# Will this change to a Trainium2 kernel pass its check?

The kernel runs 3 model parts in a row (internlm, longf, tinymoe) on the 8 cores of one Trainium2 chip. It is written with Tile and Bass and kept as a source tree under src/, which a build step joins into one file. The check builds it, runs it in the instruction-level simulator with the race detector on, and compares the outputs with a reference. The source before the change passes.

## The change

~~~diff
--- a/src/schedule.py
+++ b/src/schedule.py
@@ -63,9 +63,10 @@
         def flip_tokens(j):
             tokens2.keep_rows(k, p, self.one, j)
             tokens2.flip_tokens(k, p, self.one, j)
-        def open_links():
-            arrivals = (p.near_mix_all, *p.near_parts, p.mix_all, p.midT_all, p.parts)
-            self.connect([t[:] for t in arrivals] + [p.y_rows[:, :]], 7, "rows")
+        def near_links():
+            self.connect([t[:] for t in (p.near_mix_all, *p.near_parts)], 3, "near")
+        def own_links():
+            self.connect([t[:] for t in (p.mix_all, p.midT_all, p.parts)] + [p.y_rows[:, :]], 4, "own")
         group = attention2.near_group()
         tile = attention2.tile_group
         near_steps = (
@@ -97,7 +98,7 @@
             "X": flip_tokens,
             "P": lambda j: qkv2.project(k, p, j),
             "H": lambda j: qkv2.flip_heads(k, p, j),
-            "Q": open_links,
+            "Q": lambda n: (near_links, own_links, self.output_links)[n](),
             "q": lambda: self.load(loads2.head_loads(k, p, self.pool_core)),
             "b": lambda: self.load(loads2.bias_loads(k, p, self.core)),
             "r": lambda: self.load(loads2.row_loads(k, p)),
@@ -112,6 +113,8 @@
             "u": lambda f: own.lift(k, p, f),
             "d": lambda s: own.lower(k, p, s),
         }
+    def output_links(self):
+        self.connect([self.three.parts[:], self.three.y_all[:]], 2, "output")
     def tinymoe(self):
         k, p = self.k, self.three
         rows = self.two.near_y[:]
@@ -126,7 +129,6 @@
             experts3.lower(k, p, x, hidden[x], self.sums)
         def last():
             output3.partial(k, p, self.sums, rows)
-            self.connect([p.parts[:], p.y_all[:]], 2)
             output3.reduce(k, self.link, p)
         token_steps = (
             lambda: tokens3.flip_tokens(k, p, rows),
--- a/src/score.py
+++ b/src/score.py
@@ -7,15 +7,15 @@
 V3 K4 g0 g1 S4 O2 O3 T4 V4 N
 """
 CROSSING = """
-O0 X0 P0 H0 X1 P1 H1 g2 g3 w0
+O0 X0 P0 H0 X1 P1 H1 O4 Q0 w0
 """
 LONGF = """
-X2 x1 Y0@1 U1@1 P2 H2 a0 n0 O4 Q M B a1 a2 t0 v0 w1
-x2 Y1@2 E2@2 n1 t1 v1 X3 P3 H3
-n2 n3 n4 n5 w2 t2 v2 w3 t3 v3 W o0
-n6 o1 o2 U2 U3 Y2 U4 U0
+X2 x1 Y0@1 U1@1 P2 H2 a0 n0 g2 g3 M B a1 a2 t0 v0
+n1 x2 Y1@2 E2@2 w1 t1 v1
+n2 n3 n4 n5 Q1 X3 P3 H3 w2 w3 t2 v2 t3 v3 W o0
+n6 o1 U2 U3 Y2 U4 U0
 """
 TINYMOE = """
-m0 m1 L0 m2 A0 L1 D0 A1 E3 Y3 u0 u1 u2 d0 d1 d2 d3 d4 d5 o3 L2 D1 A2 o4 E4 Y4 D2 L3 A3 L4 D3 A4 D4 Z
+m0 m1 L0 m2 A0 o2 L1 D0 A1 E3 Y3 u0 u1 u2 d0 d1 d2 d3 d4 d5 o3 D1 L2 A2 o4 E4 Y4 D2 L3 Q2 A3 L4 D3 A4 D4 Z
 """
 
~~~

## Review

The diff splits the connect of open_links into two (near, own), takes the output connect out of last() into a step of its own, and moves several score steps. This read of src/schedule.py is to find what connect does with its second argument and its name, and how score tokens are played.

~~~text
$ cat -n src/schedule.py | sed -n '1,80p'
1	import re
2	from contextlib import ExitStack
3	from src import score
4	from src.common.exchange import exchange
5	from src.common.program import Program
6	from src.internlm import attention as attention1
7	from src.internlm import loads as loads1
8	from src.internlm import output as output1
9	from src.internlm import qkv as qkv1
10	from src.internlm import tokens as tokens1
11	from src.internlm.config import STEPS as STEPS1
12	from src.internlm.config import TILES as TILES1
13	from src.internlm.plan import Plan as Plan1
14	from src.longf import attention as attention2
15	from src.longf import loads as loads2
16	from src.longf import near, own
17	from src.longf import qkv as qkv2
18	from src.longf import tokens as tokens2
19	from src.longf.plan import Plan as Plan2
20	from src.tinymoe import experts as experts3
21	from src.tinymoe import loads as loads3
22	from src.tinymoe import output as output3
23	from src.tinymoe import tokens as tokens3
24	from src.tinymoe.plan import Plan as Plan3
25	QUARTER = STEPS1 // 4
26	class Schedule:
27	    def __init__(self, k):
28	        self.k, self.core, self.pool_core = k, k.nc.sync.partition_id(), k.nc.gpsimd.partition_id()
29	        self.one, self.two, self.three = Plan1(k), Plan2(k), Plan3(k)
30	        self.links = ExitStack()
31	        self.link = self.mark = None
32	        self.steps = self.internlm() | self.longf() | self.tinymoe()
33	    def connect(self, outs, sends, stream=None):
34	        self.links.close()
35	        self.link = self.links.enter_context(exchange(self.k.tc, outs, sends, stream))
36	    def play(self, words):
37	        for word in words.split():
38	            name, numbers, mark = re.fullmatch(r"([A-Za-z])(\d*)(?:@(\d+))?", word).groups()
39	            self.mark = mark and int(mark)
40	            self.steps[name](*map(int, numbers))
41	    def load(self, loads):
42	        self.k.stream.load(loads, self.mark)
43	    def begin(self):
44	        self.load(loads1.first_loads(self.k, self.one))
45	        self.connect([t[:] for t in self.one.mix_all + self.one.y_all], 2 * TILES1)
46	    def internlm(self):
47	        k, p = self.k, self.one
48	        return {
49	            "I": lambda: self.load(loads1.output_loads(k, p)),
50	            "R": lambda i: tokens1.statistics(k, p, i, self.pool_core),
51	            "F": lambda i: tokens1.flip_tokens(k, p, i),
52	            "G": lambda c: tokens1.fold_gain(k, p, c),
53	            "J": lambda i, q: qkv1.project(k, p, i, range(q * QUARTER, (q + 1) * QUARTER)),
54	            "K": lambda i: qkv1.flip_heads(k, p, i),
55	            "S": lambda i: attention1.weigh(k, p, i),
56	            "T": lambda i: attention1.flip_weights(k, p, i),
57	            "V": lambda i: attention1.mix_values(k, self.link, p, i),
58	            "O": lambda i: output1.project_out(k, self.link, p, i),
59	            "U": lambda i: output1.store_output(k, p, i),
60	        }
61	    def longf(self):
62	        k, p = self.k, self.two
63	        def flip_tokens(j):
64	            tokens2.keep_rows(k, p, self.one, j)
65	            tokens2.flip_tokens(k, p, self.one, j)
66	        def open_links():
67	            arrivals = (p.near_mix_all, *p.near_parts, p.mix_all, p.midT_all, p.parts)
68	            self.connect([t[:] for t in arrivals] + [p.y_rows[:, :]], 7, "rows")
69	        group = attention2.near_group()
70	        tile = attention2.tile_group
71	        near_steps = (
72	            lambda: near.begin_projection(k, p, self.one),
73	            lambda: near.end_projection(k, p),
74	            lambda: near.flip_mid(k, p),
75	            lambda: near.lift(k, p),
76	            lambda: near.begin_lower(k, p),
77	            lambda: near.lower(k, self.link, p),
78	            lambda: near.finish(k, p),
79	        )
80	        near_attention = (
~~~

Those lines show that connect closes the current link and enters exchange with outs, sends and stream; play runs words in order. This read of the rest of src/schedule.py is to find which step each letter plays and which steps send on the link.

~~~text
$ cat -n src/schedule.py | sed -n '80,159p'
80	        near_attention = (
81	            lambda: attention2.weigh(k, p, group),
82	            lambda: attention2.flip_weights(k, p, group),
83	            lambda: (attention2.mix_values(k, p, group, p.near_mix[:]), attention2.gather_near(self.link, p)),
84	        )
85	        own_steps = (
86	            lambda: attention2.scatter_own(self.link, p),
87	            lambda: own.project(k, p),
88	            lambda: own.gather_mid(k, self.link, p),
89	            lambda: own.scatter_parts(self.link, p),
90	            lambda: (own.finish(k, self.link, p), own.store_output(k, p)),
91	        )
92	        return {
93	            "x": lambda n: k.marks.mark(n),
94	            "C": lambda: k.consts.late(),
95	            "N": lambda: near.constants(k, p),
96	            "g": lambda n: near.spread_norm(k, p, n),
97	            "X": flip_tokens,
98	            "P": lambda j: qkv2.project(k, p, j),
99	            "H": lambda j: qkv2.flip_heads(k, p, j),
100	            "Q": open_links,
101	            "q": lambda: self.load(loads2.head_loads(k, p, self.pool_core)),
102	            "b": lambda: self.load(loads2.bias_loads(k, p, self.core)),
103	            "r": lambda: self.load(loads2.row_loads(k, p)),
104	            "B": lambda: self.load(loads2.step_bias_loads(k, p)),
105	            "W": lambda: self.load(loads2.own_loads(k, p, self.core)),
106	            "w": lambda j: attention2.weigh(k, p, tile(j)),
107	            "t": lambda j: attention2.flip_weights(k, p, tile(j)),
108	            "v": lambda j: attention2.mix_values(k, p, tile(j), p.mix[:, j * 128 : (j + 1) * 128]),
109	            "a": lambda n: near_attention[n](),
110	            "n": lambda n: near_steps[n](),
111	            "o": lambda n: own_steps[n](),
112	            "u": lambda f: own.lift(k, p, f),
113	            "d": lambda s: own.lower(k, p, s),
114	        }
115	    def tinymoe(self):
116	        k, p = self.k, self.three
117	        rows = self.two.near_y[:]
118	        sums, hidden = {}, {}
119	        def lift(x):
120	            sums[x] = experts3.lift(k, p, x)
121	        def gate(x):
122	            hidden[x] = experts3.gate(k, p, x, sums[x])
123	        def lower(x):
124	            if x == 0:
125	                self.sums = experts3.output_banks(k)
126	            experts3.lower(k, p, x, hidden[x], self.sums)
127	        def last():
128	            output3.partial(k, p, self.sums, rows)
129	            self.connect([p.parts[:], p.y_all[:]], 2)
130	            output3.reduce(k, self.link, p)
131	        token_steps = (
132	            lambda: tokens3.flip_tokens(k, p, rows),
133	            lambda: tokens3.scales(k, p, rows),
134	            lambda: tokens3.factors(k, p),
135	        )
136	        return {
137	            "M": lambda: self.load(loads3.small_loads(k, p)),
138	            "E": lambda x: self.load(loads3.lift_loads(k, p, x)),
139	            "Y": lambda x: self.load(loads3.lower_loads(k, p, x)),
140	            "m": lambda n: token_steps[n](),
141	            "L": lift,
142	            "A": gate,
143	            "D": lower,
144	            "Z": last,
145	        }
146	def run(tc, ins, outs, stack):
147	    with tc.manual_schedule():
148	        s = Schedule(Program(tc, ins, outs, stack))
149	        s.begin()
150	        for words in (score.INTERNLM, score.CROSSING, score.LONGF, score.TINYMOE):
151	            s.play(words)
152	        s.links.close()
~~~

src/schedule.py gave connect and the steps of each letter. This read of src/common/exchange.py is to find what opening a link does with sends and stream.

~~~text
$ cat -n src/common/exchange.py | sed -n '1,80p'
1	from contextlib import contextmanager
2	from src.common.types import CHIP
3	class Exchange:
4	    def __init__(self, handle):
5	        self.handle, self.used = handle, 0
6	    def _send(self, out, src, **pattern):
7	        sem = self.handle.sems[self.used]
8	        self.used += 1
9	        got = self.handle.remote_dma_broadcast_einops(out, src, remote_sem=sem, **pattern)
10	        self.handle.wait_inc(sem, got, acquire=[out])
11	    def gather(self, out, src, pattern, **sizes):
12	        self._send(out, src, repeat=pattern, sizes=sizes)
13	    def scatter(self, out, src, pattern, **sizes):
14	        self._send(out, src, rearrange=pattern, sizes=sizes)
15	@contextmanager
16	def exchange(tc, outs, sends, stream=None):
17	    with tc.collective(replica_groups=CHIP, shared_outs=outs, sems=sends, stream=stream) as handle:
18	        yield Exchange(handle)
~~~

Exchange takes one semaphore per send from handle.sems and hands it to wait_inc with acquire=[out]; the collective opens with shared_outs, sems and stream. This search is to find which functions in src send on a link, so that 3, 4 and 2 can be counted.

~~~text
$ grep -rnE '\.gather\(|\.scatter\(|link\b' src
src/tinymoe/output.py:12:def reduce(k, link, plan):
src/tinymoe/output.py:13:    link.scatter(plan.parts[:], plan.part[:], "R t (S c) -> S t R c")
src/tinymoe/output.py:16:    link.gather(plan.y_all[:], plan.total[:], "R t c -> S t R c")
src/schedule.py:31:        self.link = self.mark = None
src/schedule.py:35:        self.link = self.links.enter_context(exchange(self.k.tc, outs, sends, stream))
src/schedule.py:57:            "V": lambda i: attention1.mix_values(k, self.link, p, i),
src/schedule.py:58:            "O": lambda i: output1.project_out(k, self.link, p, i),
src/schedule.py:77:            lambda: near.lower(k, self.link, p),
src/schedule.py:83:            lambda: (attention2.mix_values(k, p, group, p.near_mix[:]), attention2.gather_near(self.link, p)),
src/schedule.py:86:            lambda: attention2.scatter_own(self.link, p),
src/schedule.py:88:            lambda: own.gather_mid(k, self.link, p),
src/schedule.py:89:            lambda: own.scatter_parts(self.link, p),
src/schedule.py:90:            lambda: (own.finish(k, self.link, p), own.store_output(k, p)),
src/schedule.py:130:            output3.reduce(k, self.link, p)
src/internlm/output.py:4:def project_out(k, link, plan, i):
src/internlm/output.py:10:    link.gather(plan.y_all[i][:], y[:], "R t c -> S t R c")
src/internlm/attention.py:29:def mix_values(k, link, plan, i):
src/internlm/attention.py:34:    link.gather(plan.mix_all[i][:], mix[:], "R e g t -> S e R g t")
src/longf/near.py:51:def lower(k, link, plan):
src/longf/near.py:56:        link.gather(parts[:], part[:], "R t c -> S t R c")
src/longf/own.py:20:def gather_mid(k, link, plan):
src/longf/own.py:24:    link.gather(plan.midT_all[:], plan.midT[:], "R p s t -> S p R s t")
src/longf/own.py:37:def scatter_parts(link, plan):
src/longf/own.py:38:    link.scatter(plan.parts[:], plan.part[:].rearrange("p r s t -> p r (s t)"), "R p S c -> S p R c")
src/longf/own.py:39:def finish(k, link, plan):
src/longf/own.py:46:    link.gather(plan.y_rows[:, :], plan.y[:], "R (h t) c -> S (R t) (h c)", h=2)
src/longf/attention.py:54:def gather_near(link, plan):
src/longf/attention.py:55:    link.gather(plan.near_mix_all[:], plan.near_mix[:], "R e t -> S e R t")
src/longf/attention.py:56:def scatter_own(link, plan):
src/longf/attention.py:57:    link.scatter(plan.mix_all[:], plan.mix[:], "R e (S t) -> S e R t")
~~~

A look at src/ shows near.lower, gather_near, scatter_own, gather_mid, scatter_parts and finish as senders. This read of src/longf/near.py is to find how many sends near.lower makes, and which tiles the g and n steps use.

~~~text
$ cat -n src/longf/near.py | sed -n '1,80p'
1	from src.common.consts import MASKED, keep
2	from src.common.evac import copy
3	from src.common.norms import add_parts, layer_norm
4	from src.common.pe import chain, cut, flip
5	from src.common.types import ALU, BF16, F32, FN, P
6	from src.longf.config import EPS, HIDDEN_STEPS, NEAR, NEAR_PARTS, NORMS, ROW_DOWN, ROW_NORMS, ROW_O, ROWS, STEPS, WIDTH, WINDOW, WORKERS
7	from src.longf.tokens import rows_of
8	COLUMNS = (slice(0, NEAR_PARTS[0]), slice(NEAR_PARTS[0], WIDTH))
9	BANKS = [NEAR, 2 * NEAR_PARTS[0]]
10	def constants(k, plan):
11	    nc = k.nc
12	    for n, pick in enumerate(plan.picks):
13	        nc.gpsimd.memset(pick[:], 1.0)
14	        keep(nc, pick[:], -2, ALU.is_equal, n * P - 1, 1, 0.0)
15	    nc.gpsimd.memset(plan.near_mask[:], 0.0)
16	    keep(nc, plan.near_mask[:], 1, ALU.is_ge, WINDOW - 1, -2, MASKED)
17	    keep(nc, plan.near_mask[:], -1, ALU.is_ge, WINDOW + 1, 2, MASKED)
18	def wide_chain(k, out, pairs, start, stop, banks=COLUMNS):
19	    for columns in banks:
20	        chain(k.nc, out[:, columns], [(lhsT, rhs[:, columns]) for lhsT, rhs in pairs], start=start, stop=stop)
21	def begin_projection(k, plan, before):
22	    out = plan.near_out = k.near.take("near_out", BANKS, F32)
23	    bias = (k.consts.row(ROW_O, ROWS, NEAR), plan.rows[:])
24	    wide_chain(k, out, [bias, *((pick[:], rows_of(before, n)) for n, pick in enumerate(plan.picks))], True, False)
25	def spread_norm(k, plan, n):
26	    out = k.near.take("spread", [P, BANKS[1]], F32)
27	    wide_chain(k, out, [(k.consts.row(ROW_NORMS + n, ROWS, P), plan.rows[:])], True, True)
28	    copy(k.nc, "act" if n % 2 else "dve", plan.norms[:, n, :], out[:, 0:WIDTH])
29	def norm(k, plan, out, z, which):
30	    gain, bias = (plan.norms[:NEAR, NORMS.index(f"{x}_{which}"), :] for x in "gb")
31	    layer_norm(k.nc, out, z, gain, bias, EPS, plan.scratch.take(), plan.near_wide[:], k.consts.half[:])
32	def end_projection(k, plan):
33	    wide_chain(k, plan.near_out, [(plan.near_mix_all[:, r, :], plan.w_o[:, r, :]) for r in range(WORKERS)], False, True)
34	    norm(k, plan, plan.near_mid[:], plan.near_out[:, 0:WIDTH], "a")
35	def flip_mid(k, plan):
36	    bank = k.flips.take("flip", [P, STEPS, NEAR], BF16)
37	    flip(k.nc, bank, cut(plan.near_mid[:]), k.consts.ident)
38	    copy(k.nc, "dve", plan.near_midT[:], bank[:])
39	def lift(k, plan):
40	    bank = k.sums.take("near_hidden", [P, HIDDEN_STEPS, NEAR], F32)
41	    ones = k.consts.ident[0:HIDDEN_STEPS, 0:HIDDEN_STEPS].unsqueeze(2).to_broadcast([HIDDEN_STEPS, HIDDEN_STEPS, NEAR])
42	    k.nc.tensor.matmul(bank[:], lhsT=plan.b_up[:], rhs=ones, start=True, stop=False)
43	    for f in range(HIDDEN_STEPS):
44	        pairs = [(plan.w_up[:, s, f * P : (f + 1) * P], plan.near_midT[:, s, :]) for s in range(STEPS)]
45	        chain(k.nc, bank[:, f, :], pairs, start=False, stop=f == HIDDEN_STEPS - 1)
46	    k.nc.scalar.activation(plan.near_hidden[:], bank[:], FN.Gelu_apprx_tanh)
47	def begin_lower(k, plan):
48	    out = plan.near_down = k.near.take("near_down", BANKS, F32)
49	    bias = (k.consts.row(ROW_DOWN, ROWS, NEAR, k.consts.eighth), plan.rows[:])
50	    wide_chain(k, out, [bias, (k.consts.eighth[:NEAR, :NEAR], plan.near_mid[:])], True, False)
51	def lower(k, link, plan):
52	    pairs = [(plan.near_hidden[:, f, :], plan.w_down[:, f, :]) for f in range(HIDDEN_STEPS)]
53	    for columns, part, parts, engine in zip(COLUMNS, plan.near_part, plan.near_parts, ("act", "dve")):
54	        wide_chain(k, plan.near_down, pairs, False, True, [columns])
55	        copy(k.nc, engine, part[:], plan.near_down[:, columns])
56	        link.gather(parts[:], part[:], "R t c -> S t R c")
57	def finish(k, plan):
58	    for columns, parts in zip(COLUMNS, plan.near_parts):
59	        add_parts(k.nc, plan.near_sum[:, columns], parts[:])
60	    norm(k, plan, plan.near_y[:], plan.near_sum[:], "m")
~~~

near.lower gives two sends and gather_near one, so three on near; own sends are scatter_own, gather_mid, scatter_parts and finish, so four. A new hazard: g2 and g3 now run between n0 and n1, and spread_norm and begin_projection both take from k.near. This read of src/common/program.py is to find how many PSUM places k.near has.

~~~text
$ cat -n src/common/program.py | sed -n '1,80p'
1	from src.common.arena import END, SMALL, Area, Arena, Banks
2	from src.common.consts import Consts
3	from src.common.order import Marks
4	from src.common.stream import Stream
5	CONSTANTS_END = SMALL + 1088
6	class Program:
7	    def __init__(self, tc, ins, outs, stack):
8	        self.tc, self.nc, self.ins, self.outs = tc, tc.nc, ins, outs
9	        self.arena = Arena(tc, stack)
10	        self.consts = Consts(self.nc, Area(self.arena, SMALL, CONSTANTS_END))
11	        self.marks = Marks(self.nc)
12	        self.stream = Stream(tc, self.marks)
13	        self.flips = Banks(self.arena, [0, 1])
14	        self.pairs = Banks(self.arena, [2, 3])
15	        self.wide = Banks(self.arena, [2, 3, 4, 5], width=2)
16	        self.turns = Banks(self.arena, [5, 4])
17	        self.mixes = Banks(self.arena, [5])
18	        self.heads = Banks(self.arena, [6])
19	        self.outputs = Banks(self.arena, [7])
20	        self.near = Banks(self.arena, [2, 3], width=2)
21	        self.scores = Banks(self.arena, [4, 5])
22	        self.sums = Banks(self.arena, [6, 7])
23	        self.lifts = Banks(self.arena, [2, 3, 4, 5])
24	    def area(self, start=CONSTANTS_END, end=END):
25	        return Area(self.arena, start, end)
~~~

src/common/program.py line 20 gives k.near one place, banks 2 and 3, so near_out of n0 and spread of g2 and g3 share bank 2 on. This search is to find how the docs treat tiles placed at overlapping offsets and an old tile accessed later.

~~~text
$ grep -rnE 'overlap|offset=|share.*(bytes|bank)|another tensor|stale' docs
(library or docs, not printed)
~~~

docs/trainium-docs/programming-models/02-tile.md, line 48, says that offset tiles may overlap and that Tile adds waits at the first write. This read of the lines about it is to find what happens when the older tile is accessed after the newer one was written.

~~~text
$ cat -n docs/trainium-docs/programming-models/02-tile.md | sed -n '44,76p'
(library or docs, not printed)
~~~

The score order is n0, then g2 and g3, then n1. This read of src/longf/config.py is to find the NEAR and NEAR_PARTS sizes that BANKS is made of, to decide whether both tiles truly cover the same bytes.

~~~text
$ grep -rnE . src/longf/config.py
1:TOKENS = 512
2:WIDTH = 768
3:TILES = TOKENS // 128
4:HEAD = 64
5:HEADS = 2
6:WORKERS = 6
7:STEPS = WIDTH // 128
8:QKV = 3 * HEADS * HEAD
9:HIDDEN = 3072
10:HIDDEN_STEPS = HIDDEN // 8 // 128
11:OWN = TOKENS // 8
12:HALF = WIDTH // 2
13:SCALE = 0.125
14:EPS = 1e-5
15:WINDOW = 128
16:FIRST_TILE = 1
17:SOURCE_CORES = 3
18:NEAR = 96
19:NEAR_TILES = 3
20:NEAR_PARTS = (512, 256)
21:NORMS = ("g_a", "b_a", "g_m", "b_m")
22:ROW_QKV, ROW_O, ROW_DOWN, ROW_NORMS = 0, 1, 2, 3
23:ROWS = ROW_NORMS + len(NORMS)
~~~

docs/trainium-docs/programming-models/02-tile.md, line 48, shows that a first write waits for the last use of the older tile; near_out is used in n0 and n1, and NEAR_PARTS[0] is 512, so both tiles fill banks 2 and 3. This search is to find what order manual_schedule keeps.

~~~text
$ grep -rnE manual_schedule docs/trainium-docs/programming-models
(library or docs, not printed)
~~~

src/longf/near.py issues wide_chain for near_out in n0 and again in n1, and for spread in g2 and g3. This read of src/common/pe.py is to find whether chain puts every such matmul on one engine.

~~~text
$ cat -n src/common/pe.py | sed -n '1,30p'
1	from math import prod
2	from src.common.types import P
3	def chain(nc, out, pairs, start=True, stop=True):
4	    pairs = list(pairs)
5	    for n, (lhsT, rhs) in enumerate(pairs):
6	        nc.tensor.matmul(out, lhsT=lhsT, rhs=rhs, start=start and n == 0, stop=stop and n == len(pairs) - 1)
7	def flip(nc, out, blocks, ident):
8	    for n, block in enumerate(blocks):
9	        nc.tensor.transpose(out[: prod(block.shape[1:]), n, :], block, ident[: block.shape[0], : block.shape[0]])
10	def cut(ap, width=P):
11	    return [ap[:, at : at + width] for at in range(0, ap.shape[-1], width)]
~~~

src/common/pe.py line 6 shows that each matmul of a chain goes to nc.tensor, and 02-tile.md line 184 shows that a manual schedule opened without engines=, as in src/schedule.py line 147, keeps the written order on every engine. So spread in g2 stands ahead of n1 on that engine and waits for near_out's last use, which comes in n1. Does the check report a deadlock on this changed order?

## Verdict

1. The change splits the old rows link into near and own links, opens the output link in a step of its own (Q2) instead of in last(), and moves words. Among these g2 and g3 leave the place before n0 and now stand between n0 and n1.
2. src/common/program.py line 20 gives k.near one place, banks 2 and 3. near_out (near.py line 22) is 2 * 512 F32 wide, and spread (line 26) is the same, so both fill both banks.
3. near_out is written in n0, added to in n1 (line 33) and read by the norm on line 34. Before the change g2 and g3 had copied out their spread tiles before n0 wrote near_out.
4. A first write to an overlapping tile waits for the last use of the older tile. The spread matmul of g2 therefore waits for n1. schedule.py line 147 fixes the written order, and pe.py line 6 puts both chains on nc.tensor, so n1 stands behind g2. That is a cycle. The norm on line 34 reads g_a and b_a, places 0 and 1 of plan.norms, while g2 and g3 fill places 2 and 3.
5. Send counts fit: near 1 + 2 = 3, own 4, output 2.
6. The new barrier streams were not fully closed. They stay open, weighed below the cycle.
7. The risk that weighs most is step 4: the build likely reports a deadlock.

Forecast: deadlock.

## The check

~~~text
tile_stack_internlm_longf_tinymoe.py: 36 modules, 1132 lines
E   concourse.bass_interp.DeadlockException: Deadlock detected!
E   Tile spread_236_1282 (needed by I-1283, InstMatmult from src/common/pe.py:6) is waiting for a slot of tag 'spread_236' (without tag= or offset=, a tile's tag is its name) of pool 'banks' (bufs=1); live tiles on the bytes of that tag's free slots: near_out_235_1275.
E   If tiles on the same bytes must be live at the same time, give one of them other bytes, for example with offset= or a larger ring window.
Core 0 deadlocked waiting for tile slot spread_236_1282 (space=PSUM, bytes=524288, tag=Some("spread_236_banks_100")) in I-1283
(cores stuck: [0]; every core's waits and its program are in check.log)
1 failed
~~~

## Finding the cause

The check reports the deadlock: spread_236 waits for a slot that near_out_235 holds live. The lines read show that g2 and g3 take banks 2 and 3 after n0 has written near_out and before n1 uses it. Does the kernel pass once both words stand directly ahead of n0?

Tile's scheduler refuses the build: spread_236, needed by the matmul of src/common/pe.py line 6, waits for bytes on which near_out_235 is live. src/common/program.py line 20 gives k.near one place, banks 2 and 3, and both tiles are 1024 F32 wide. begin_projection (n0, near.py line 22) opens near_out, and end_projection (n1, lines 33 and 34) has its last use. The change to src/score.py moved g2 and g3 from CROSSING, ahead of n0, to behind it. spread_norm (line 26) now takes the same banks while near_out is live. Under tc.manual_schedule its matmul stands ahead of n1's matmuls on nc.tensor, so it waits for a use that cannot issue before it.

~~~diff
--- a/src/score.py
+++ b/src/score.py
@@ -10,7 +10,7 @@
 O0 X0 P0 H0 X1 P1 H1 O4 Q0 w0
 """
 LONGF = """
-X2 x1 Y0@1 U1@1 P2 H2 a0 n0 g2 g3 M B a1 a2 t0 v0
+X2 x1 Y0@1 U1@1 P2 H2 a0 g2 g3 n0 M B a1 a2 t0 v0
 n1 x2 Y1@2 E2@2 w1 t1 v1
 n2 n3 n4 n5 Q1 X3 P3 H3 w2 w3 t2 v2 t3 v3 W o0
 n6 o1 U2 U3 Y2 U4 U0
~~~

The build likely gets past the wait on near_out, since both spread tiles are copied out before n0 writes near_out, and the kernel likely passes. What stays open is the early opening of the output link, whose bytes and whose barrier were not fully followed.

~~~text
tile_stack_internlm_longf_tinymoe.py: 36 modules, 1132 lines
Relative error of output 0 in the simulator: 3.731e-03
Relative error of output 1 in the simulator: 7.224e-03
Relative error of output 2 in the simulator: 8.281e-03
1 passed
~~~

## Why

The changed src/score.py played g2 and g3 between n0 and n1. In src/longf/near.py, n0 opens near_out and n1 adds to it and reads it, while g2 and g3 each take a spread tile. All of these come from k.near, whose one place in src/common/program.py is banks 2 and 3. The build stopped with "Deadlock detected!": spread_236 waited for bytes on which near_out_235 was live, and the matmuls of n1 stood behind it in the written order on nc.tensor. Moving g2 and g3 directly ahead of n0, with the split and moved links left as changed, made the check pass.

Read before the verdict: src/schedule.py:1-80, src/schedule.py:80-159, src/common/exchange.py:1-80, src/longf/near.py:1-80, src/common/program.py:1-80, docs/trainium-docs/programming-models/02-tile.md:44-76, src/common/pe.py:1-30.
